# Will this change to a Trainium2 kernel pass its check?

The kernel runs 3 model parts in a row (internlm, longf, tinymoe) on the 8 cores of one Trainium2 chip. It is written with Tile and Bass and kept as a source tree under src/, which a build step joins into one file. The check builds it, runs it in the instruction-level simulator with the race detector on, and compares the outputs with a reference. The source before the change passes.

## The change

~~~diff
--- a/src/common/program.py
+++ b/src/common/program.py
@@ -13,7 +13,7 @@
         self.flips = Banks(self.arena, [0, 1])
         self.spread = Banks(self.arena, [2, 3, 4, 5])
         self.pairs = Banks(self.arena, [2, 3])
-        self.wide = Banks(self.arena, [2, 3, 4, 5], width=2)
+        self.wide = Banks(self.arena, [4, 5, 0, 1], width=2)
         self.turns = Banks(self.arena, [5, 4])
         self.mixes = Banks(self.arena, [5])
         self.heads = Banks(self.arena, [7, 6])
--- a/src/common/softmax.py
+++ b/src/common/softmax.py
@@ -3,7 +3,10 @@
     for n, score in enumerate(scores):
         low, bias, total = (small[:, m, n : n + 1] for m in range(3))
         nc.vector.reduce_max(low, score, axis=FREE, negate=True)
-        nc.vector.tensor_single_scalar(bias, low, scale, ALU.mult)
+        if scale == 1.0:
+            bias = low
+        else:
+            nc.vector.tensor_single_scalar(bias, low, scale, ALU.mult)
         nc.scalar.activation(weights[n], score, FN.Exp, bias=bias, scale=scale, accum_out=total)
 def normalize(nc, weights, small):
     for n, tile in enumerate(weights):
--- a/src/longf/attention.py
+++ b/src/longf/attention.py
@@ -3,7 +3,7 @@
 from src.common.pe import chain, flip
 from src.common.softmax import softmax
 from src.common.types import BF16, CORES, F32, P
-from src.longf.config import HEAD, HEADS, NEAR, NEAR_TILES, SCALE, TILES
+from src.longf.config import HEAD, HEADS, NEAR, NEAR_TILES, TILES
 @dataclass(frozen=True)
 class Group:
     queries: slice
@@ -23,18 +23,17 @@
     out = k.scores.take("score2", [group.count, width], F32)
     mine = slice(h * HEAD, (h + 1) * HEAD)
     keys = plan.qkT[mine, 1, group.keys[0] * P : (group.keys[-1] + 1) * P]
-    k.nc.tensor.matmul(out[:], lhsT=plan.qkT[mine, 0, group.queries], rhs=keys, start=True, stop=False)
-    adds = masks(k, plan, group)
-    for last, (at, mask) in enumerate(adds, 1):
-        pair = (k.consts.ident[: group.count, : group.count], mask[:])
-        chain(k.nc, out[:, at : at + mask.shape[-1]], [pair], start=False, stop=last == len(adds))
+    for n, (at, mask) in enumerate(masks(k, plan, group)):
+        lhsT = k.consts.ident[: group.count, : group.count]
+        k.nc.tensor.matmul(out[:, at : at + mask.shape[-1]], lhsT=lhsT, rhs=mask[:], start=n == 0, stop=False, skip_group_check=True)
+    k.nc.tensor.matmul(out[:], lhsT=plan.qkT[mine, 0, group.queries], rhs=keys, start=False, stop=True, skip_group_check=True)
     return out
 def score_heads(k, plan, group):
     plan.scored[group] = [score(k, plan, group, h)[:] for h in range(HEADS)]
 def soften(k, plan, group):
     tiles = plan.weighted[group] = [plan.weights.take() for _ in range(HEADS)]
     flat = [t[: group.count].rearrange("t j r -> t (j r)")[:, : len(group.keys) * P] for t in tiles]
-    softmax(k.nc, flat, plan.scored[group], SCALE, plan.small.take()[: group.count])
+    softmax(k.nc, flat, plan.scored[group], 1.0, plan.small.take()[: group.count])
 def weigh(k, plan, group):
     score_heads(k, plan, group)
     soften(k, plan, group)
@@ -50,9 +49,8 @@
 def mix_values(k, plan, group, out):
     sums = k.sums.take("mix2", [P, group.count], F32)
     for h in range(HEADS):
-        at = 2 * HEADS * HEAD + h * HEAD
         turned = plan.weighted[group][h]
-        pairs = [(plan.qkv[:, key, at : at + HEAD], turned[:, n, : group.count]) for n, key in enumerate(group.keys)]
+        pairs = [(plan.v[:, key, h * HEAD : (h + 1) * HEAD], turned[:, n, : group.count]) for n, key in enumerate(group.keys)]
         chain(k.nc, sums[h * HEAD : (h + 1) * HEAD, :], pairs)
     copy(k.nc, "act", out, sums[:] if group.count == NEAR else sums[:].rearrange("e (s t) -> e s t", s=CORES))
 def owned(plan, j):
--- a/src/longf/near.py
+++ b/src/longf/near.py
@@ -65,9 +65,10 @@
         wide_chain(k, plan.near_down, pairs, False, True, [h])
         copy(k.nc, engine, part[:, HALVES[h]], plan.near_down[h][:])
     rows.scatter(link, plan.near_parts[:], part[:])
-def sum_parts(k, link, plan):
-    out = half_tiles(k, "near_sum", NEAR_OWN)
-    wide_chain(k, out, [(plan.near_owners[:], plan.near_parts[:])], True, True)
-    norm_rows(k, plan, plan.near_rows[:], out)
+def sum_parts(k, plan):
+    plan.near_sums = half_tiles(k, "near_sum", NEAR_OWN)
+    wide_chain(k, plan.near_sums, [(plan.near_owners[:], plan.near_parts[:])], True, True)
+def norm_sums(k, link, plan):
+    norm_rows(k, plan, plan.near_rows[:], plan.near_sums)
     rows.gather(link, plan.near_out_rows[:], plan.near_rows[:])
 
--- a/src/longf/plan.py
+++ b/src/longf/plan.py
@@ -1,7 +1,7 @@
 from src.common.arena import D
 from src.common.memory import BIASES, EARLY, GATHERED, LATE, WEIGHTS2, WORK, WORK_END, X_OWN, Y_ALL
 from src.common.types import BF16, CORES, F32, P
-from src.longf.config import HALF, HEADS, HIDDEN_STEPS, NEAR, NEAR_OWN, NEAR_TILES, OWN, QKV, ROWS, STEPS, TILES, TOKENS, WIDTH
+from src.longf.config import HALF, HEAD, HEADS, HIDDEN_STEPS, NEAR, NEAR_OWN, NEAR_TILES, OWN, QKV, ROWS, STEPS, TILES, TOKENS, WIDTH
 class Plan:
     def __init__(self, k):
         a = k.arena
@@ -21,7 +21,7 @@
         self.weights = s.ring("weights2", [P, 3, P], BF16, 4, "attn2-crit2")
         self.weightsT = s.ring("weights2T", [P, 3, P], BF16, 4, "attn2-crit2")
         self.small = s.ring("small2", [P, 4, HEADS], F32, 4, "attn2-crit2")
-        self.qkv = s.take("qkv2", [P, TILES, QKV], BF16, "attn2-crit2")
+        self.v = s.take("v2", [P, TILES, HEADS * HEAD], BF16, "attn2-crit2")
         self.qkT = s.take("qk2T", [P, 2, TOKENS], BF16, "attn2-crit2")
         self.near_mask = s.take("near_mask", [NEAR, NEAR_TILES * P], BF16, "attn2-crit2")
         s = k.area(WORK, WORK_END - 1760)
@@ -48,7 +48,7 @@
         s = k.area(D + 1536, D + 3520)
         self.norms = s.take("norms", [P, 2, HALF], BF16, "attn2-ffn2")
         self.params = s.take("params", [P, 2 * STEPS + 1, 8], F32, "attn2-ffn2")
-        s = k.area(WORK_END - 1760, WORK_END - 128)
+        s = k.area(WORK_END - 1760, WORK_END - 160)
         self.scratch = s.ring("scratch2", [P, 24], F32, 2, "crit2-ffn2")
     def _own(self, k):
         s = k.area(X_OWN, Y_ALL)
--- a/src/longf/qkv.py
+++ b/src/longf/qkv.py
@@ -1,15 +1,23 @@
 from src.common.evac import copy
-from src.common.pe import chain, flip
-from src.common.types import BF16, F32, P
-from src.longf.config import HEAD, HEADS, QKV, ROW_QKV, ROWS, STEPS
+from src.common.pe import chain
+from src.common.types import F32, P
+from src.longf.config import HEAD, HEADS, ROW_QKV, ROWS, SCALE, STEPS
 WIDE = HEADS * HEAD
-def project(k, plan, j):
-    out = k.sums.take("qkv2", [P, QKV], F32)
-    bias = (k.consts.row(ROW_QKV, ROWS, P), plan.rows[:, 0:QKV])
-    chain(k.nc, out[:], [bias, *((plan.flipped[j][:, s, :], plan.w_qkv[:, s, :]) for s in range(STEPS))])
-    copy(k.nc, "act", plan.qkv[:, j, :], out[:])
-def flip_heads(k, plan, j):
-    bank = k.flips.take("flip", [P, 2, P], BF16)
-    flip(k.nc, bank, [plan.qkv[:, j, n * WIDE : (n + 1) * WIDE] for n in range(2)], k.consts.ident)
-    copy(k.nc, "dve", plan.qkT[:, :, j * P : (j + 1) * P], bank[:])
+QUERY, KEY, VALUE = range(3)
+def columns(which):
+    return slice(which * WIDE, (which + 1) * WIDE)
+def project(k, plan, j, *parts):
+    out, ones = k.sums.take("qkv2", [P, len(parts), P], F32), k.consts.row(ROW_QKV, ROWS, P)
+    for n, which in enumerate(parts):
+        bias, w = plan.rows[:, columns(which)], plan.w_qkv[:, :, columns(which)]
+        steps = [(plan.flipped[j][:, s, :], w[:, s, :]) for s in range(STEPS)]
+        pairs = [(ones, bias), *steps] if which == VALUE else [(bias, ones), *((w, xT) for xT, w in steps)]
+        chain(k.nc, out[:, n, :], pairs)
+    for n, which in enumerate(parts):
+        if which == VALUE:
+            copy(k.nc, "act", plan.v[:, j, :], out[:, n, :])
+        elif which == KEY:
+            copy(k.nc, "dve", plan.qkT[:, KEY, j * P : (j + 1) * P], out[:, n, :])
+        else:
+            k.nc.scalar.mul(plan.qkT[:, QUERY, j * P : (j + 1) * P], out[:, n, :], SCALE)
 
--- a/src/longf/tokens.py
+++ b/src/longf/tokens.py
@@ -6,7 +6,9 @@
     return before.y_near[FIRST_TILE + j][:]
 def flip_tokens(k, plan, before, j):
     plan.flipped[j] = plan.xT.take() if j < TILES - 1 else plan.last_xT
-    bank = k.flips.take("flip", [P, STEPS, P], BF16)
-    flip(k.nc, bank, cut(rows_of(before, j)), k.consts.ident)
-    copy(k.nc, "act" if j == TILES - 1 else "dve", plan.flipped[j][:], bank[:])
+    blocks, half = cut(rows_of(before, j)), STEPS // 2
+    for h, engine in enumerate(("dve", "act")):
+        bank, mine = k.flips.take("flip", [P, half, P], BF16), slice(h * half, (h + 1) * half)
+        flip(k.nc, bank, blocks[mine], k.consts.ident)
+        copy(k.nc, engine, plan.flipped[j][:, mine, :], bank[:])
 
--- a/src/schedule.py
+++ b/src/schedule.py
@@ -111,7 +111,8 @@
             lambda: near.lift(k, p),
             lambda: near.begin_lower(k, p),
             lambda: near.lower(k, self.link, p),
-            lambda: near.sum_parts(k, self.link, p),
+            lambda: near.sum_parts(k, p),
+            lambda: near.norm_sums(k, self.link, p),
         )
         near_attention = (
             lambda: attention2.score_heads(k, p, group),
@@ -140,8 +141,7 @@
             "flip_rows": lambda: params2.flip_rows(k, p),
             "spread_norm": lambda n: own.spread_norm(k, p, n),
             "flip2": lambda j: tokens2.flip_tokens(k, p, self.one, j),
-            "project2": lambda j: qkv2.project(k, p, j),
-            "flip_heads2": lambda j: qkv2.flip_heads(k, p, j),
+            "project2": lambda j, *parts: qkv2.project(k, p, j, *parts or (qkv2.KEY, qkv2.QUERY, qkv2.VALUE)),
             "links": lambda n: (own_links, last_links)[n](),
             "load_heads": lambda: self.load(loads2.head_loads(k, p, self.pool_core)),
             "load_biases": lambda: self.load(loads2.bias_loads(k, p, self.core)),
@@ -185,8 +185,9 @@
             "load_small": lambda: self.load(loads3.small_loads(k, p)),
             "load_lift": lambda x, *which: self.load(loads3.lift_loads(k, p, x, which or (0, 1))),
             "load_lower": lambda x: self.load(loads3.lower_loads(k, p, x)),
-            "widen_gain": lambda: k.nc.scalar.copy(p.gain[:], p.gain_raw[:]),
+            "merge_gains": lambda: tokens3.merge_gains(k, p, self.two),
             "flip3": lambda: tokens3.flip_tokens(k, p, self.two),
+            "keep3": lambda: tokens3.keep_tokens(k, p, self.two),
             "scales": lambda: tokens3.scales(k, p),
             "factors": lambda: tokens3.factors(k, p),
             "lift": lift,
--- a/src/score.py
+++ b/src/score.py
@@ -43,7 +43,6 @@
 near_consts = step("near_consts")
 flip2 = step("flip2")
 project2 = step("project2")
-flip_heads2 = step("flip_heads2")
 links = step("links")
 load_own = step("load_own")
 weigh2 = step("weigh2")
@@ -66,7 +65,8 @@
 load_small = step("load_small")
 flip_rows = step("flip_rows")
 scales = step("scales")
-widen_gain = step("widen_gain")
+merge_gains = step("merge_gains")
+keep3 = step("keep3")
 flip3 = step("flip3")
 factors = step("factors")
 lift = step("lift")
@@ -87,27 +87,26 @@
     square(4, 1), add_squares(4), mix(3), q(4, 0), near_part(3), q(4, 1), raise_heads(4), turn(4),
 )
 CROSSING = (
-    near_sum(1), q(0, 0), near_sum(2), q(0, 1), raise_query(), near_sum(3), wake(16), mark_sent(1), load_lift(1, 1, after=1),
-    load_lift(0, 1),
-    flip_heads(4), score(4), flip2(0), begin_weights(4), project2(0), flip2(1), flip_heads2(0), project2(1), wake(8), flip_heads2(1), flip2(2),
-    project2(2), mark(2), hold_sends(2), heads(1), flip_heads2(2), wake(6),
+    near_sum(1), wake(10), near_sum(2), wake(10), near_sum(3), wake(10), mark_sent(1), load_lift(1, 1, after=1), load_lift(0, 1),
+    flip2(0), project2(0), flip2(1), project2(1), wake(4), flip2(2), project2(2, 1, 2), mark(2), hold_sends(2), heads(1),
 )
 LONGF = (
     near_attend(0), near_attend(1), near(0), wake(16), near_attend(2), near_attend(3), heads(2), mark_sent(3),
     load_lift(0, 0, after=3), load_lower(0), load_small(),
-    end_weights(4), flip_weights(4), flip_rows(), mix(4), wake(16),
-    near(1), near_part(4, "act", "act"), far_out(1), near(2), near(3), near(4), far_copy(1), wake(8), near(5), near(6), heads(3),
-    near_sum(4), far_out(2), wake(8),
-    near(7), heads(4), mark_sent(4), load_lift(2, 1, after=4), load_lift(2, 0), far_copy(2), turn_query(), far_out(3), far_copy(3), flip2(3),
-    project2(3), flip_query(), weigh2(0), flip_heads2(3), score(0), widen_gain(),
+    flip_heads(4), score(4), project2(2, 0), q(0, 0), begin_weights(4), q(0, 1), raise_query(), flip_rows(),
+    near(1), far_out(1), near(2), near(3), far_copy(1), near(4), wake(8), near(5), near(6), heads(3),
+    end_weights(4), far_out(2), far_copy(2), flip_weights(4), wake(8), mix(4),
+    near(7), near_part(4, "act", "act"), near(8), heads(4), mark_sent(4), load_lift(2, 1, after=4), load_lift(2, 0),
+    merge_gains(), turn_query(), far_out(3), far_copy(3), weigh2(0), flip_query(), wake(8),
 )
 TINYMOE = (
-    flip3(), begin_weights(0), weigh2(1), flip_weights2(0), lift(0, 0), mix2(0), end_weights(0), lift(0, 1), flip_weights2(1), weigh2(2),
-    flip_weights(0), lift(0, 2), mix2(1), mix(0), heads(0), weigh2(3), lift(0, 3), flip_weights2(2), far_out(4), far_copy(4), mix2(2),
-    flip_weights2(3), mix2(3), load_own(), links(0), own(0), near_part(0), load_lower(1), load_lift(3),
-    load_lower(2), lift(1, 0), scales(), lift(1, 1), far_out(0), lift(1, 2), far_copy(0), factors(), gate(0), lift(1, 3), gate(1),
-    spread_norm(0), spread_norm(1), first_sum(), lower(0), lift(2, 0), lift(2, 1), own(1), lift(2, 2), lift(2, 3), own(2), mark_sent(6),
-    load_lift(4, after=6), load_lower(3), load_lower(4), gate(2), lower(1), expert(3), own_lift(0), own_lift(1), own_lift(2),
+    flip3(), keep3(), lift(0, 0), flip_weights2(0), mix2(0), weigh2(1), lift(0, 1), near_sum(4), score(0), lift(0, 2), begin_weights(0),
+    flip_weights2(1), mix2(1), lift(0, 3), end_weights(0), scales(), lift(1, 0), flip_weights(0), factors(), lift(1, 1), mix(0), heads(0),
+    gate(0), flip2(3), far_out(4), far_copy(4), project2(3), lift(1, 2), weigh2(2), lift(1, 3), weigh2(3), gate(1), flip_weights2(2),
+    flip_weights2(3), mix2(2), mix2(3), load_own(), links(0), own(0), near_part(0), load_lower(1), load_lift(3),
+    load_lower(2), far_out(0), far_copy(0), lift(2, 0), lift(2, 1),
+    spread_norm(0), spread_norm(1), first_sum(), lower(0), lift(2, 2), lift(2, 3), own(1), gate(2), lower(1), own(2), mark_sent(6),
+    load_lift(4, after=6), load_lower(3), load_lower(4), expert(3), own_lift(0), own_lift(1), own_lift(2),
     own_lower(0), own_lower(1), own_lower(2), own(3), own_lower(3), own_lower(4), own_lower(5), own(4), links(1), send_far(),
     store_near(1, 2, 3, 4), store_far(), expert(4), own(5), lower(4), finish(0), own(6), own(7), finish(1), finish(2),
 )
--- a/src/tinymoe/experts.py
+++ b/src/tinymoe/experts.py
@@ -1,11 +1,12 @@
 from src.common.pe import chain
 from src.common.types import ALU, F32, FN, P
 from src.tinymoe.config import BANK_COLUMNS, EXPERTS, HIDDEN_STEPS, SOURCE_WIDTH, STEPS, TOKENS, WIDTH
+from src.tinymoe.tokens import ORDER
 def lift_banks(k, count=2):
     return [k.lifts.take("lift", [P, HIDDEN_STEPS, TOKENS], F32) for _ in range(count)]
 def lift_matrix(k, plan, w, bank, steps):
     for f in steps:
-        last = chain(k.nc, bank[:, f, :], [(w[:, s, f * P : (f + 1) * P], plan.hT[:, s, :]) for s in range(STEPS)])
+        last = chain(k.nc, bank[:, f, :], [(w[:, s, f * P : (f + 1) * P], plan.hT[:, s, :]) for s in ORDER])
     return last
 def lift(k, plan, x, quarter, sums):
     which, half = divmod(quarter, 2)
--- a/src/tinymoe/plan.py
+++ b/src/tinymoe/plan.py
@@ -33,9 +33,9 @@
         self.yT = d.take("yT", [P, source, TOKENS], BF16, "moe-moe2")
         self.squares = d.take("squares", [P, source, TOKENS], BF16, "moe")
         self.hidden = k.area(D, D + 1536).ring("hidden3", [P, HIDDEN_STEPS, TOKENS], BF16, 2, "moe-moe2")
-        s = k.area(WORK_END - 128, WORK_END)
+        s = k.area(WORK_END - 160, WORK_END)
         self.gain_raw = s.take("gain3", [P, STEPS // 2, 2], BF16, "attn2-moe2")
-        self.gain = s.take("gain3_wide", [P, STEPS // 2, 2], F32, "attn2-moe2")
+        self.merged = s.take("merged", [P, 2, STEPS], F32, "attn2-moe2")
         self.gates = s.take("gates", [TOKENS, EXPERTS], BF16, "attn2-moe2")
         s = k.area(D + 28_672, D + 36_864)
         self.parts = s.take("parts3", [TOKENS, CORES, COLUMNS], BF16, "ffn2-out")
--- a/src/tinymoe/tokens.py
+++ b/src/tinymoe/tokens.py
@@ -1,20 +1,31 @@
-from src.common.evac import scaled
 from src.common.norms import scale_and_shift
 from src.common.pe import chain, flip
 from src.common.types import ALU, BF16, F32, FN, P
+from src.longf.config import NORMS, ROW_NORMS
 from src.longf.params import norm_of, pair_columns
 from src.tinymoe.config import EPS, EXPERTS, SOURCE_WIDTH, STEPS, TOKENS
 SOURCE_STEPS = SOURCE_WIDTH // P
+ORDER = [n + at for n in range(SOURCE_STEPS) for at in range(0, STEPS, SOURCE_STEPS)]
+def merge_gains(k, plan, before):
+    for which in range(2):
+        row = ROW_NORMS + NORMS.index(("g_m", "b_m")[which])
+        source = before.params[:, SOURCE_STEPS : 2 * SOURCE_STEPS, row]
+        for at in range(0, STEPS, SOURCE_STEPS):
+            gain = plan.gain_raw[:].rearrange("p s b -> p (s b)")[:, at : at + SOURCE_STEPS]
+            k.nc.vector.tensor_tensor(plan.merged[:, which, at : at + SOURCE_STEPS], source, gain, ALU.mult)
 def flip_tokens(k, plan, before):
-    for b, engine in enumerate(("act", "dve")):
-        bank, mine = k.flips.take("flip", [P, SOURCE_STEPS // 2, TOKENS], BF16), range(b, SOURCE_STEPS, 2)
-        flip(k.nc, bank, [before.near_out_rows[:, pair_columns(n)] for n in mine], k.consts.ident)
-        for n in mine:
-            gain, bias = norm_of(before, "m", n, pairs=True)
-            scale_and_shift(k.nc, engine, plan.yT[:, n, :], bank[:, n // 2, :], gain, bias)
-    for n in range(STEPS):
-        engine = "act" if n % 4 == 3 else "dve"
-        scaled(k.nc, engine, plan.hT[:, n, :], plan.yT[:, n % SOURCE_STEPS, :], plan.gain[:, n // 2, n % 2 : n % 2 + 1])
+    plan.banks = []
+    for b in range(2):
+        bank = k.flips.take("flip", [P, SOURCE_STEPS // 2, TOKENS], BF16)
+        flip(k.nc, bank, [before.near_out_rows[:, pair_columns(n)] for n in range(b, SOURCE_STEPS, 2)], k.consts.ident)
+        plan.banks.append(bank)
+    for n in ORDER:
+        gain, bias = (plan.merged[:, which, n : n + 1] for which in range(2))
+        scale_and_shift(k.nc, ("dve", "act")[n % 2], plan.hT[:, n, :], plan.banks[n % 2][:, n % SOURCE_STEPS // 2, :], gain, bias)
+def keep_tokens(k, plan, before):
+    for n in range(SOURCE_STEPS):
+        gain, bias = norm_of(before, "m", n, pairs=True)
+        scale_and_shift(k.nc, ("dve", "act")[n % 2], plan.yT[:, n, :], plan.banks[n % 2][:, n // 2, :], gain, bias)
 def scales(k, plan):
     nc = k.nc
     nc.scalar.activation(plan.squares[:], plan.yT[:], FN.Square)
~~~

## Review

The diff moves the banks of wide in src/common/program.py from [2, 3, 4, 5] to [4, 5, 0, 1], so wide now overlaps flips on banks 0 and 1. This look reads that file around the hunk: which bank sets overlap, how does Banks order tiles that share a bank, and what do lifts and sums map to?

~~~text
$ cat -n src/common/program.py | sed -n '1,60p'
1	from src.common.arena import END, SMALL, Area, Arena, Banks
2	from src.common.consts import Consts
3	from src.common.order import Marks
4	from src.common.stream import Stream
5	CONSTANTS_END = SMALL + 1376
6	class Program:
7	    def __init__(self, tc, ins, outs, stack):
8	        self.tc, self.nc, self.ins, self.outs = tc, tc.nc, ins, outs
9	        self.arena = Arena(tc, stack)
10	        self.consts = Consts(self.nc, Area(self.arena, SMALL, CONSTANTS_END))
11	        self.marks = Marks(tc)
12	        self.stream = Stream(tc, self.marks)
13	        self.flips = Banks(self.arena, [0, 1])
14	        self.spread = Banks(self.arena, [2, 3, 4, 5])
15	        self.pairs = Banks(self.arena, [2, 3])
16	        self.wide = Banks(self.arena, [2, 3, 4, 5], width=2)
17	        self.turns = Banks(self.arena, [5, 4])
18	        self.mixes = Banks(self.arena, [5])
19	        self.heads = Banks(self.arena, [7, 6])
20	        self.parts = Banks(self.arena, [4, 5])
21	        self.far = Banks(self.arena, [6, 7])
22	        self.near = Banks(self.arena, [2, 3])
23	        self.scores = Banks(self.arena, [4, 5, 0, 1, 0, 1, 0, 1, 0, 1])
24	        self.sums = Banks(self.arena, [6, 7])
25	        self.lifts = Banks(self.arena, [2, 3, 4, 5])
26	        self.lone = Banks(self.arena, [0])
27	        self.own = Banks(self.arena, [0, 4, 5])
28	    def area(self, start=CONSTANTS_END, end=END):
29	        return Area(self.arena, start, end)
~~~

Those lines list which sets share banks: flips, lone, own and scores use banks 0 or 1, lifts uses 2 to 5. Line 1 imports Area, Arena and Banks from src/common/arena.py. This look reads that file: what happens when a take lands on a bank or a byte range whose earlier tile is still in use, and what does a lifetime label such as attn2-moe2 do?

~~~text
$ cat -n src/common/arena.py | sed -n '1,80p'
1	from math import prod
2	from src.common.types import BYTES
3	SLOT = 36_864
4	A, B, C, D = (n * SLOT for n in range(4))
5	SMALL = 4 * SLOT
6	END = 212_800
7	BANK = 2048
8	PHASES = ("load", "attn1", "proj1", "attn2", "crit2", "ffn2", "moe", "moe2", "out")
9	def size_of(shape, dtype):
10	    return -(-prod(shape[1:]) * BYTES[dtype] // 32) * 32
11	class Arena:
12	    def __init__(self, tc, stack):
13	        self.pool = stack.enter_context(tc.sbuf_pool(name="arena", bufs=1))
14	        self.banks = stack.enter_context(tc.psum_pool(name="banks", bufs=1))
15	        self.spots = []
16	        self.count = 0
17	    def fresh(self, name):
18	        self.count += 1
19	        return f"{name}_{self.count}"
20	    def claim(self, name, at, size, life):
21	        first, last = (PHASES.index(x) for x in (life.split("-") * 2)[:2])
22	        assert at % 32 == 0 and at + size <= END, (name, at, size)
23	        for other, lo, hi, since, until in self.spots:
24	            clash = at < hi and lo < at + size and first <= until and since <= last
25	            assert not clash, f"{name} and {other} share bytes"
26	        self.spots.append((name, at, at + size, first, last))
27	    def put(self, name, shape, dtype, at):
28	        label = self.fresh(name)
29	        return self.pool.tile(list(shape), dtype, name=label, tag=label, offset=at)
30	    def sbuf(self, name, shape, dtype, at, life):
31	        self.claim(name, at, size_of(shape, dtype), life)
32	        return self.put(name, shape, dtype, at)
33	    def psum(self, name, shape, dtype, bank):
34	        assert bank + -(-prod(shape[1:]) * BYTES[dtype] // BANK) <= 8, name
35	        label = self.fresh(name)
36	        return self.banks.tile(list(shape), dtype, name=label, tag=label, offset=bank * BANK)
37	class Area:
38	    def __init__(self, arena, start, end):
39	        self.arena, self.at, self.end = arena, start, end
40	    def _room(self, name, shape, dtype, count=1):
41	        at = self.at
42	        self.at += size_of(shape, dtype) * count
43	        assert self.at <= self.end, f"{name} ends at {self.at}, past {self.end}"
44	        return at
45	    def take(self, name, shape, dtype, life):
46	        return self.arena.sbuf(name, shape, dtype, self._room(name, shape, dtype), life)
47	    def ring(self, name, shape, dtype, count, life):
48	        return Ring(self.arena, name, shape, dtype, self._room(name, shape, dtype, count), count, life)
49	class Banks:
50	    def __init__(self, arena, banks, width=1):
51	        self.arena, self.places, self.turn = arena, banks[::width], 0
52	    def take(self, name, shape, dtype):
53	        bank = self.places[self.turn % len(self.places)]
54	        self.turn += 1
55	        return self.arena.psum(name, shape, dtype, bank)
56	class Ring:
57	    def __init__(self, arena, name, shape, dtype, at, count, life):
58	        self.arena, self.name, self.shape, self.dtype, self.at, self.count, self.turn = arena, name, list(shape), dtype, at, count, 0
59	        self.size = size_of(shape, dtype)
60	        arena.claim(name, at, self.size * count, life)
61	    def take(self):
62	        at = self.at + self.size * (self.turn % self.count)
63	        self.turn += 1
64	        return self.arena.put(self.name, self.shape, self.dtype, at)
~~~

Each take makes a new tile at a fixed bank offset and advances a turn counter; claim asserts on byte clashes by lifetime, while psum takes have no such assert. The diff interleaves lift(0, 0) to lift(1, 1) with near_sum(4), score(0) and flip_weights(0), and lift banks come from lifts. This look reads src/tinymoe/experts.py before the change: how long does each lift bank stay in use?

~~~text
$ cat -n src/tinymoe/experts.py | sed -n '1,60p'
1	from src.common.pe import chain
2	from src.common.types import ALU, F32, FN, P
3	from src.tinymoe.config import BANK_COLUMNS, EXPERTS, HIDDEN_STEPS, SOURCE_WIDTH, STEPS, TOKENS, WIDTH
4	def lift_banks(k, count=2):
5	    return [k.lifts.take("lift", [P, HIDDEN_STEPS, TOKENS], F32) for _ in range(count)]
6	def lift_matrix(k, plan, w, bank, steps):
7	    for f in steps:
8	        last = chain(k.nc, bank[:, f, :], [(w[:, s, f * P : (f + 1) * P], plan.hT[:, s, :]) for s in range(STEPS)])
9	    return last
10	def lift(k, plan, x, quarter, sums):
11	    which, half = divmod(quarter, 2)
12	    if half == 0:
13	        sums += lift_banks(k, 1)
14	    lift_matrix(k, plan, (plan.gate, plan.up)[which][x], sums[which], (2 * half, 2 * half + 1))
15	def gate(k, plan, x, sums):
16	    nc = k.nc
17	    gated, lifted, hidden = plan.gated.take(), plan.lifted.take(), plan.hidden.take()
18	    wide = [P, HIDDEN_STEPS, TOKENS]
19	    nc.vector.tensor_tensor(gated[:], sums[0][:], plan.root[:].unsqueeze(1).to_broadcast(wide), ALU.mult)
20	    nc.scalar.activation(gated[:], gated[:], FN.Silu)
21	    nc.vector.tensor_tensor(lifted[:], sums[1][:], plan.factor[:, x, :].unsqueeze(1).to_broadcast(wide), ALU.mult)
22	    nc.vector.tensor_tensor(hidden[:], gated[:], lifted[:], ALU.mult)
23	    return hidden
24	def lower(k, plan, x, hidden, sums):
25	    if x == EXPERTS - 1:
26	        for c, bank in enumerate(sums):
27	            residual(k, plan, c, bank)
28	    for c, bank in enumerate(sums):
29	        for f in range(HIDDEN_STEPS):
30	            columns = plan.down[x][:, f, c * BANK_COLUMNS : (c + 1) * BANK_COLUMNS]
31	            first, last = (x, f) == (0, 0), (x, f) == (EXPERTS - 1, HIDDEN_STEPS - 1)
32	            end = k.nc.tensor.matmul(bank[:], lhsT=hidden[:, f, :], rhs=columns, start=first, stop=last, skip_group_check=True)
33	    return end
34	def residual(k, plan, c, bank):
35	    for at in range(0, BANK_COLUMNS, 2 * P):
36	        s = (c * BANK_COLUMNS + at) // (2 * P) % (SOURCE_WIDTH // (2 * P))
37	        for b in range(2):
38	            out = bank[:, at + b : at + 2 * P : 2]
39	            k.nc.tensor.matmul(out, lhsT=plan.yT[:, 2 * s + b, :], rhs=k.consts.eighth[:], start=False, stop=False, skip_group_check=True)
40	def output_banks(k):
41	    return [k.arena.psum("down3", [TOKENS, BANK_COLUMNS], F32, bank) for bank in (1, 6, 7)][: WIDTH // BANK_COLUMNS]
~~~

Because psum takes are unchecked by claim, each set of banks in the diff (wide, scores, flips, lifts, sums) needs its complete list of takers. This look greps all of src/ for takes from those and the other sets: which function takes from which bank set, and with which file and line?

~~~text
$ grep -rnE 'k\.(flips|spread|pairs|wide|turns|mixes|heads|parts|far|near|scores|sums|lifts|lone|own)\b' src
src/tinymoe/tokens.py:10:        bank, mine = k.flips.take("flip", [P, SOURCE_STEPS // 2, TOKENS], BF16), range(b, SOURCE_STEPS, 2)
src/tinymoe/tokens.py:21:    total = k.sums.take("squares", [TOKENS, 1], F32)
src/tinymoe/tokens.py:32:    root = k.sums.take("root", [P, TOKENS], F32)
src/tinymoe/tokens.py:35:    factor = k.sums.take("factor", [P, EXPERTS, TOKENS], F32)
src/tinymoe/experts.py:5:    return [k.lifts.take("lift", [P, HIDDEN_STEPS, TOKENS], F32) for _ in range(count)]
src/schedule.py:137:            "wake": lambda n: keep_warm(k.nc, k.flips.take("warm", [P, P], F32)[:], k.consts.ident[:], n),
src/internlm/tokens.py:11:        columns, bank = slice(n * size, (n + 1) * size), k.spread.take("gain", [P, size], F32)
src/internlm/tokens.py:34:        bank = k.flips.take("flip", [P, HALF, P], BF16)
src/internlm/output.py:11:        bank = (k.parts if i else k.far).take("share", [P, READ // 2], F32)
src/internlm/output.py:21:        bank = k.flips.take("sums", [P, READ // 2], F32)[spot, :]
src/internlm/output.py:32:    out = plan.far_sums[i] = k.far.take("far", [P, FAR_COLUMNS], F32)
src/internlm/attention.py:8:    ring = (k.pairs if i else k.parts) if i < BANK_TILES else k.wide
src/internlm/attention.py:33:        bank = (k.flips if count == TILES else k.turns).take("turn", [P, count, P], BF16)
src/internlm/attention.py:38:    out = (k.sums if i == TILES - 1 else k.mixes).take("mix", [HEAD, QUERIES, P], F32)
src/internlm/qkv.py:11:    plan.projected[i] = k.heads.take("qkv", [P, QKV], F32)
src/internlm/qkv.py:42:    bank = k.flips.take("flip", [P, len(heads), P], BF16)
src/longf/params.py:8:    bank = k.flips.take("flip", [P, BLOCKS, 8], BF16)
src/longf/tokens.py:9:    bank = k.flips.take("flip", [P, STEPS, P], BF16)
src/longf/near.py:21:    return [k.near.take(name, [count, HALF], F32) for _ in range(2)]
src/longf/near.py:41:        bank = k.flips.take("flip", [P, STEPS // 2, NEAR], BF16)
src/longf/near.py:48:    bank = k.sums.take("near_hidden", [P, HIDDEN_STEPS, NEAR], F32)
src/longf/own.py:10:    out = k.lone.take("out2", [P, HALF], F32)
src/longf/own.py:19:    bank = k.lone.take("flip", [P, BLOCKS, P], BF16)
src/longf/own.py:28:    out = k.sums.take("spread", [P, HALF], F32)
src/longf/own.py:34:    bank = k.own.take("hidden2", [P, TOKENS], F32)
src/longf/own.py:38:    bank = k.own.take("down2", [P, TOKENS], F32)
src/longf/own.py:53:    bank = k.lone.take("rows", [P, BLOCKS, P], F32)
src/longf/attention.py:23:    out = k.scores.take("score2", [group.count, width], F32)
src/longf/attention.py:44:        bank = k.flips.take("flip", [P, len(group.keys), group.count], BF16)
src/longf/attention.py:51:    sums = k.sums.take("mix2", [P, group.count], F32)
src/longf/qkv.py:7:    out = k.sums.take("qkv2", [P, QKV], F32)
src/longf/qkv.py:12:    bank = k.flips.take("flip", [P, 2, P], BF16)
~~~

The sums of lift hold one bank from lifts for each of the two matrices, gate and up, until gate reads both, and the grep shows src/internlm/attention.py line 8 as the one taker of wide, with pairs or parts otherwise, plus turns at line 33 and mixes at line 38. This look reads that file: which call takes which banks, when are they read last, and does score(0) between the lifts fall on banks the lifts hold?

~~~text
$ cat -n src/internlm/attention.py | sed -n '1,50p'
1	from src.common.evac import copy
2	from src.common.pe import chain, flip
3	from src.common.softmax import exponents, normalize
4	from src.common.types import BF16, F32, P
5	from src.internlm.config import HEAD, QUERIES, SCALE, TILES
6	BANK_TILES = 4
7	def score(k, plan, i, g):
8	    ring = (k.pairs if i else k.parts) if i < BANK_TILES else k.wide
9	    out = ring.take("score", [P, i + 1, P], F32)
10	    query, keys = plan.qkT[:, i, g, :], plan.qkT[:, :, QUERIES, :]
11	    for first in range(0, i + 1, BANK_TILES):
12	        last = min(first + BANK_TILES, i + 1)
13	        k.nc.tensor.matmul(out[:, first:last, :], lhsT=query, rhs=keys[:, first:last, :], start=True, stop=last <= i)
14	    chain(k.nc, out[:, i, :], [(k.consts.ident[:], k.consts.upto[:])], start=False)
15	    return out
16	def score_heads(k, plan, i):
17	    plan.scores[i] = [score(k, plan, i, g)[:].rearrange("t j r -> t (j r)") for g in range(QUERIES)]
18	def begin_weights(k, plan, i):
19	    tiles = plan.weighted[i] = [plan.weights.take() for _ in range(QUERIES)]
20	    flat = [t[:].rearrange("t j r -> t (j r)")[:, : (i + 1) * P] for t in tiles]
21	    plan.scored[i] = flat, plan.small.take()[:]
22	    exponents(k.nc, flat, plan.scores[i], SCALE, plan.scored[i][1])
23	def end_weights(k, plan, i):
24	    normalize(k.nc, *plan.scored[i])
25	def weigh(k, plan, i):
26	    score_heads(k, plan, i)
27	    begin_weights(k, plan, i)
28	    end_weights(k, plan, i)
29	def flip_weights(k, plan, i, engines=("dve", "act")):
30	    count = i + 1
31	    turned = plan.weightsT.take()
32	    for g, engine in enumerate(engines):
33	        bank = (k.flips if count == TILES else k.turns).take("turn", [P, count, P], BF16)
34	        flip(k.nc, bank, [plan.weighted[i][g][:, j, :] for j in range(count)], k.consts.ident)
35	        copy(k.nc, engine, turned[:, :count, g, :], bank[:])
36	    plan.weighted[i] = turned
37	def mix_values(k, plan, i):
38	    out = (k.sums if i == TILES - 1 else k.mixes).take("mix", [HEAD, QUERIES, P], F32)
39	    chain(k.nc, out[:], [(plan.v[:, j, :], plan.weighted[i][:, j]) for j in range(i + 1)])
40	    plan.mixed[i] = plan.mix.take()
41	    copy(k.nc, "act", plan.mixed[i][:], out[:])
~~~

The diff also changes score, soften and mix_values in src/longf/attention.py. This look reads that file before the change: which banks do its functions take, and how do the masks enter the scores?

~~~text
$ cat -n src/longf/attention.py | sed -n '1,70p'
1	from dataclasses import dataclass
2	from src.common.evac import copy
3	from src.common.pe import chain, flip
4	from src.common.softmax import softmax
5	from src.common.types import BF16, CORES, F32, P
6	from src.longf.config import HEAD, HEADS, NEAR, NEAR_TILES, SCALE, TILES
7	@dataclass(frozen=True)
8	class Group:
9	    queries: slice
10	    count: int
11	    keys: range
12	def near_group():
13	    return Group(slice(1, 2 * NEAR, 2), NEAR, range(NEAR_TILES))
14	def tile_group(j):
15	    return Group(slice(j * P, (j + 1) * P), P, range(max(0, j - 1), min(TILES, j + 2)))
16	def masks(k, plan, group):
17	    if group.count == NEAR:
18	        return [(0, plan.near_mask)]
19	    own = group.queries.start // P
20	    return [(n * P, k.consts.since if key < own else k.consts.upto) for n, key in enumerate(group.keys) if key != own]
21	def score(k, plan, group, h):
22	    width = len(group.keys) * P
23	    out = k.scores.take("score2", [group.count, width], F32)
24	    mine = slice(h * HEAD, (h + 1) * HEAD)
25	    keys = plan.qkT[mine, 1, group.keys[0] * P : (group.keys[-1] + 1) * P]
26	    k.nc.tensor.matmul(out[:], lhsT=plan.qkT[mine, 0, group.queries], rhs=keys, start=True, stop=False)
27	    adds = masks(k, plan, group)
28	    for last, (at, mask) in enumerate(adds, 1):
29	        pair = (k.consts.ident[: group.count, : group.count], mask[:])
30	        chain(k.nc, out[:, at : at + mask.shape[-1]], [pair], start=False, stop=last == len(adds))
31	    return out
32	def score_heads(k, plan, group):
33	    plan.scored[group] = [score(k, plan, group, h)[:] for h in range(HEADS)]
34	def soften(k, plan, group):
35	    tiles = plan.weighted[group] = [plan.weights.take() for _ in range(HEADS)]
36	    flat = [t[: group.count].rearrange("t j r -> t (j r)")[:, : len(group.keys) * P] for t in tiles]
37	    softmax(k.nc, flat, plan.scored[group], SCALE, plan.small.take()[: group.count])
38	def weigh(k, plan, group):
39	    score_heads(k, plan, group)
40	    soften(k, plan, group)
41	def flip_weights(k, plan, group):
42	    turned = []
43	    for h, engine in enumerate(("dve", "act")):
44	        bank = k.flips.take("flip", [P, len(group.keys), group.count], BF16)
45	        weights = plan.weighted[group][h]
46	        flip(k.nc, bank, [weights[: group.count, n, :] for n in range(len(group.keys))], k.consts.ident)
47	        turned.append(plan.weightsT.take())
48	        copy(k.nc, engine, turned[h][:, : len(group.keys), : group.count], bank[:])
49	    plan.weighted[group] = turned
50	def mix_values(k, plan, group, out):
51	    sums = k.sums.take("mix2", [P, group.count], F32)
52	    for h in range(HEADS):
53	        at = 2 * HEADS * HEAD + h * HEAD
54	        turned = plan.weighted[group][h]
55	        pairs = [(plan.qkv[:, key, at : at + HEAD], turned[:, n, : group.count]) for n, key in enumerate(group.keys)]
56	        chain(k.nc, sums[h * HEAD : (h + 1) * HEAD, :], pairs)
57	    copy(k.nc, "act", out, sums[:] if group.count == NEAR else sums[:].rearrange("e (s t) -> e s t", s=CORES))
58	def owned(plan, j):
59	    return plan.mix[:].rearrange("e (s j t) -> e s j t", s=CORES, j=TILES)[:, :, j, :]
60	def gather_near(link, plan):
61	    link.gather(plan.near_mix_all[:], plan.near_mix[:], "R e t -> S e R t")
62	def scatter_own(link, plan):
63	    link.scatter(plan.mix_all[:], plan.mix[:], "R e (S t) -> S e R t")
~~~

Lines 8 and 33 of src/internlm/attention.py show score(0) taking from parts and flip_weights(0) from turns, so banks 4 and 5 each; the diff puts lift(1, 0) before flip_weights(0), and lifts gives its third take bank 4. Which src/schedule.py entries call lift and flip_weights, does anything else take lifts first, and what do project2, mark and load_lift run? (The full step order in src/score.py stays unread.)

~~~text
$ cat -n src/schedule.py | sed -n '125,204p'
125	            lambda: own.gather_mid(k, self.link, p),
126	            lambda: own.scatter_parts(self.link, p, 0),
127	            lambda: own.scatter_parts(self.link, p, 1),
128	            lambda: own.add(k, p),
129	            lambda: own.finish(k, p),
130	            lambda: own.send(self.link, p),
131	        )
132	        return {
133	            "mark": lambda n: k.marks.pass_by(k.nc.tensor, n),
134	            "mark_sent": lambda n: k.marks.pass_by(k.nc.gpsimd, n),
135	            "hold_sends": lambda n: k.marks.hold_sends(n),
136	            "late_consts": lambda: k.consts.late(),
137	            "wake": lambda n: keep_warm(k.nc, k.flips.take("warm", [P, P], F32)[:], k.consts.ident[:], n),
138	            "warm": lambda n, bank=0: keep_warm(k.nc, k.arena.psum("warm", [P, 512], F32, bank)[:], p.w_o[:, 0, 0:512], 2 * n),
139	            "near_consts": lambda: near.constants(k, p),
140	            "flip_rows": lambda: params2.flip_rows(k, p),
141	            "spread_norm": lambda n: own.spread_norm(k, p, n),
142	            "flip2": lambda j: tokens2.flip_tokens(k, p, self.one, j),
143	            "project2": lambda j: qkv2.project(k, p, j),
144	            "flip_heads2": lambda j: qkv2.flip_heads(k, p, j),
145	            "links": lambda n: (own_links, last_links)[n](),
146	            "load_heads": lambda: self.load(loads2.head_loads(k, p, self.pool_core)),
147	            "load_biases": lambda: self.load(loads2.bias_loads(k, p, self.core)),
148	            "load_rows": lambda: self.load(loads2.row_loads(k, p)),
149	            "load_own": lambda: loads2.load_own_rows(k, p, self.one),
150	            "weigh2": lambda j: attention2.weigh(k, p, tile(j)),
151	            "flip_weights2": lambda j: attention2.flip_weights(k, p, tile(j)),
152	            "mix2": lambda j: attention2.mix_values(k, p, tile(j), attention2.owned(p, j)),
153	            "near_attend": lambda n: near_attention[n](),
154	            "near": lambda n: near_steps[n](),
155	            "own": lambda n: own_steps[n](),
156	            "own_lift": lambda f: own.lift(k, p, f),
157	            "own_lower": lambda s: own.lower(k, p, s),
158	        }
159	    def tinymoe(self):
160	        k, p = self.k, self.three
161	        sums, hidden = {}, {}
162	        def lift(x, *quarters):
163	            for quarter in quarters or range(4):
164	                experts3.lift(k, p, x, quarter, sums.setdefault(x, []))
165	        def gate(x):
166	            hidden[x] = experts3.gate(k, p, x, sums[x])
167	        pipeline = Pipeline(k.tc)
168	        def step(x):
169	            hidden[x] = pipeline.step(k, p, x, hidden[x - 1], self.sums)
170	        def lower(x):
171	            if x == 0:
172	                self.sums = experts3.output_banks(k)
173	            experts3.lower(k, p, x, hidden[x], self.sums)
174	        last_steps = (
175	            lambda: (output3.partial(k, p, self.sums), output3.scatter(self.link, p)),
176	            lambda: output3.finish(k, self.link, p),
177	            lambda: self.link.collect(
178	                [self.two.landed, p.landed],
179	                lambda: (own.store_output(k, self.two), output3.store(k, p)),
180	                ENGINE.SP,
181	                ENGINE.Activation,
182	            ),
183	        )
184	        return {
185	            "load_small": lambda: self.load(loads3.small_loads(k, p)),
186	            "load_lift": lambda x, *which: self.load(loads3.lift_loads(k, p, x, which or (0, 1))),
187	            "load_lower": lambda x: self.load(loads3.lower_loads(k, p, x)),
188	            "widen_gain": lambda: k.nc.scalar.copy(p.gain[:], p.gain_raw[:]),
189	            "flip3": lambda: tokens3.flip_tokens(k, p, self.two),
190	            "scales": lambda: tokens3.scales(k, p),
191	            "factors": lambda: tokens3.factors(k, p),
192	            "lift": lift,
193	            "gate": gate,
194	            "lower": lower,
195	            "expert": step,
196	            "finish": lambda n: last_steps[n](),
197	        }
198	def run(tc, ins, outs, stack):
199	    with tc.manual_schedule():
200	        s = Schedule(Program(tc, ins, outs, stack))
201	        s.begin()
202	        for steps in (score.INTERNLM, score.CROSSING, score.LONGF, score.TINYMOE):
203	            s.play(steps)
204	        s.links.close()
~~~

The bank 4 overlap of lift(1, 0) with flip_weights(0) depends on how Tile treats two tiles at one explicit offset. Nothing read so far shows that. This look greps docs for the offset argument and for overlap handling: which file decides whether a later tile at the same bytes waits for the release of an earlier tile?

~~~text
$ grep -rnE 'overlap|offset is not None|offset: *(int|Optional)|deadlock|Deadlock|cycle' docs
(library or docs, not printed)
~~~

Lines 162 to 166 of src/schedule.py give sums per expert in step order, and line 199 sets manual_schedule; docs/SKILL.md line 169 points to the section of programming-models/02-tile.md on waits. Lines 125 to 204 did not show the flip_weights entry. This look finds in that page how tiles at one place release: on which lines does it treat overlapping, released or evicted tiles?

~~~text
$ grep -rnE '[Ww]hy Tile makes|releas|offset=|overlap|[Dd]eadlock|same (bytes|address|slot)' docs/trainium-docs/programming-models/02-tile.md
(library or docs, not printed)
~~~

Banks 4 and 5 decide the main hazard, so the callers must be complete: the entries for score, begin_weights and flip_weights, every caller of lift_banks, and the constants TILES, QUERIES, HIDDEN_STEPS and TOKENS behind the tile sizes. Which lines of src/ define and call them, and does any other caller advance lifts before lift(0, 0)?

~~~text
$ grep -rnE 'flip_weights|lift_banks|attention\.(score|begin|end|mix)|experts3?\.lift|^(TILES|QUERIES|STEPS|SOURCE_WIDTH|WIDTH|TOKENS|HIDDEN_STEPS|HIDDEN|EXPERTS|SCALE|HEADS|NEAR_TILES|NEAR|P|NORMS|ROW_NORMS|WORK_END)\b.*=|^(TILES|QUERIES|P|HEADS|NEAR), |lift\(|WORK_END' src
src/tinymoe/experts.py:4:def lift_banks(k, count=2):
src/tinymoe/experts.py:10:def lift(k, plan, x, quarter, sums):
src/tinymoe/experts.py:13:        sums += lift_banks(k, 1)
src/tinymoe/config.py:1:TOKENS = 96
src/tinymoe/config.py:2:WIDTH = 1536
src/tinymoe/config.py:3:SOURCE_WIDTH = 768
src/tinymoe/config.py:4:EXPERTS = 5
src/tinymoe/config.py:5:HIDDEN = 512
src/tinymoe/config.py:6:STEPS = WIDTH // 128
src/tinymoe/config.py:7:HIDDEN_STEPS = HIDDEN // 128
src/tinymoe/plan.py:2:from src.common.memory import GATHERED, WORK, WORK_END
src/tinymoe/plan.py:21:        s = k.area(WORK + 2048, WORK_END - 3296)
src/tinymoe/plan.py:36:        s = k.area(WORK_END - 128, WORK_END)
src/tinymoe/pipeline.py:3:from src.tinymoe.experts import lift_banks, lift_matrix, lower
src/tinymoe/pipeline.py:12:        banks, gated, lifted, hidden = lift_banks(k), plan.gated.take(), plan.lifted.take(), plan.hidden.take()
src/score.py:28:flip_weights = step("flip_weights")
src/score.py:50:flip_weights2 = step("flip_weights2")
src/score.py:80:    spread_gain(), wake(20), scale(0), flip(0), stats(0), load_w_o(), load_biases(), load_rows(), load_lift(1, 0),
src/score.py:84:    kv(3, 0), late_consts(), kv(3, 1), flip_weights(1), scale(4), q(3, 0), flip_heads(2), mix(1), q(3, 1), raise_heads(3),
src/score.py:86:    near_consts(), flip_weights(2, "act", "act"), begin_weights(3), kv(4, 0), mix(2), kv(4, 1), end_weights(3), flip_weights(3), near_part(2),
src/score.py:90:    near_sum(1), q(0, 0), near_sum(2), q(0, 1), raise_query(), near_sum(3), wake(16), mark_sent(1), load_lift(1, 1, after=1),
src/score.py:91:    load_lift(0, 1),
src/score.py:97:    load_lift(0, 0, after=3), load_lower(0), load_small(),
src/score.py:98:    end_weights(4), flip_weights(4), flip_rows(), mix(4), wake(16),
src/score.py:101:    near(7), heads(4), mark_sent(4), load_lift(2, 1, after=4), load_lift(2, 0), far_copy(2), turn_query(), far_out(3), far_copy(3), flip2(3),
src/score.py:105:    flip3(), begin_weights(0), weigh2(1), flip_weights2(0), lift(0, 0), mix2(0), end_weights(0), lift(0, 1), flip_weights2(1), weigh2(2),
src/score.py:106:    flip_weights(0), lift(0, 2), mix2(1), mix(0), heads(0), weigh2(3), lift(0, 3), flip_weights2(2), far_out(4), far_copy(4), mix2(2),
src/score.py:107:    flip_weights2(3), mix2(3), load_own(), links(0), own(0), near_part(0), load_lower(1), load_lift(3),
src/score.py:108:    load_lower(2), lift(1, 0), scales(), lift(1, 1), far_out(0), lift(1, 2), far_copy(0), factors(), gate(0), lift(1, 3), gate(1),
src/score.py:109:    spread_norm(0), spread_norm(1), first_sum(), lower(0), lift(2, 0), lift(2, 1), own(1), lift(2, 2), lift(2, 3), own(2), mark_sent(6),
src/score.py:110:    load_lift(4, after=6), load_lower(3), load_lower(4), gate(2), lower(1), expert(3), own_lift(0), own_lift(1), own_lift(2),
src/schedule.py:84:            "flip_weights": lambda i, *engines: attention1.flip_weights(k, p, i, engines or ("dve", "act")),
src/schedule.py:111:            lambda: near.lift(k, p),
src/schedule.py:119:            lambda: attention2.flip_weights(k, p, group),
src/schedule.py:151:            "flip_weights2": lambda j: attention2.flip_weights(k, p, tile(j)),
src/schedule.py:156:            "own_lift": lambda f: own.lift(k, p, f),
src/schedule.py:162:        def lift(x, *quarters):
src/schedule.py:164:                experts3.lift(k, p, x, quarter, sums.setdefault(x, []))
src/internlm/config.py:2:TOKENS = 640
src/internlm/config.py:3:WIDTH = 2048
(67 lines in all)
~~~

Line 48 of 02-tile.md makes the first write of an offset tile wait for the last use of earlier tiles on its bytes. Line 206 names the deadlock, and no takers of lifts precede lift(0, 0). If the diff's 160-byte area broke an assert of arena.py, that would refuse earlier, and the diff imports NORMS and ROW_NORMS. Which lines place tiles below WORK_END, and do both names exist?

~~~text
$ grep -rnE 'WORK_END|NORMS\b' src
src/tinymoe/plan.py:2:from src.common.memory import GATHERED, WORK, WORK_END
src/tinymoe/plan.py:21:        s = k.area(WORK + 2048, WORK_END - 3296)
src/tinymoe/plan.py:36:        s = k.area(WORK_END - 128, WORK_END)
src/internlm/plan.py:2:from src.common.memory import GATHERED, WORK, WORK_END, X_OWN, Y_ALL
src/internlm/plan.py:50:        s = k.area(WORK, WORK_END)
src/common/memory.py:8:WORK_END = END
src/longf/params.py:2:from src.longf.config import HIDDEN_STEPS, NORMS, ROW_NORMS, ROWS, STEPS, WIDTH
src/longf/params.py:16:    rows = [ROW_NORMS + NORMS.index(f"{x}_{which}") for x in "gb"]
src/longf/config.py:21:NORMS = ("g_a", "b_a", "g_m", "b_m")
src/longf/config.py:22:ROW_QKV, ROW_O, ROW_DOWN, ROW_NORMS = 0, 1, 2, 3
src/longf/config.py:23:ROWS = ROW_NORMS + len(NORMS)
src/longf/plan.py:2:from src.common.memory import BIASES, EARLY, GATHERED, LATE, WEIGHTS2, WORK, WORK_END, X_OWN, Y_ALL
src/longf/plan.py:27:        s = k.area(WORK, WORK_END - 1760)
src/longf/plan.py:35:        self.last_xT = a.sbuf("last_x2T", [P, STEPS, P], BF16, WORK_END - 3296, "crit2")
src/longf/plan.py:51:        s = k.area(WORK_END - 1760, WORK_END - 128)
src/longf/own.py:5:from src.longf.config import EPS, HALF, HIDDEN_STEPS, NORMS, OWN, ROW_DOWN, ROW_NORMS, ROW_O, ROWS, ROWS_A_TILE, STEPS, TILES, TOKENS, WORKERS
src/longf/own.py:30:        row = k.consts.row(ROW_NORMS + NORMS.index(LAST[n]), ROWS, OWN)
src/longf/loads.py:5:from src.longf.config import FIRST_TILE, HALF, HEAD, HEADS, NORMS, OWN, ROW_DOWN, ROW_NORMS, ROW_O, ROW_QKV, ROWS_A_TILE, TILES, WORKERS
src/longf/loads.py:20:    for row, name in ((ROW_O, "b_o"), (ROW_DOWN, "b_down"), *((ROW_NORMS + n, name) for n, name in enumerate(NORMS))):
~~~

Lines 48 and 206 of docs/trainium-docs/programming-models/02-tile.md govern the bank 4 hazard between lift(1, 0) and flip_weights(0), but the grep printed single lines. This look reads the offset section: does the wait cover PSUM tiles of one pool, and does it hold when the earlier tile is still to be written afterwards?

~~~text
$ cat -n docs/trainium-docs/programming-models/02-tile.md | sed -n '46,72p'
(library or docs, not printed)
~~~

The grep shows NORMS and ROW_NORMS exist, and src/internlm/plan.py line 50 opens an area up to WORK_END; its takes stay unread. The page answers for pools in SBUF or PSUM: a first write waits for the last use of earlier tiles on its bytes. Does the check end in the cycle that lift(1, 0) and flip_weights(0) form on bank 4?

## Verdict

1. The change moves lift(1, 0) ahead of flip_weights(0), and leaves lift(1, 1) after it. Before (src/score.py 106-108), flip_weights(0) came first and lift(1, 0) later.
2. lifts is [2, 3, 4, 5] (program.py 25). lift takes one bank per even quarter (experts.py 12-13): lift(0, 0) bank 2, lift(0, 2) bank 3, lift(1, 0) bank 4. The other taker, pipeline.py line 12, serves expert(3) later.
3. flip_weights(0) has count 1 and takes two tiles from turns, [5, 4] (attention.py 32-33), so one lies in bank 4 at the offset of the lift tile.
4. The order is manual (schedule.py 199). 02-tile.md line 48 makes the first write of the turn tile wait for the last use of the lift tile. lift(1, 1) still writes that tile, and gate(1) reads it. Those lift matmuls stand behind the flip on the tensor engine, which line 206 calls a deadlock.
5. Closed: the 160-byte area holds 32 + 96 + 32 (STEPS 12, EXPERTS 5); score(0) takes parts, banks 4 and 5, before lift(1, 0); NORMS and ROW_NORMS exist.
6. Open: near_sums across near_part(4) (near.py unread), the masks' start flag in score, the ring of xT for project2(2, 0), and takes of internlm/plan.py line 50 near WORK_END. They weigh less than the cycle, although an assert there would refuse first.

Forecast: deadlock.

## The check

~~~text
tile_stack_internlm_longf_tinymoe.py: 40 modules, 1604 lines
E   concourse.bass_interp.DeadlockException: Deadlock detected!
E   Tile x2_own_85_195 (needed by I-2098, InstDMACopy from src/longf/loads.py:32) is waiting for a slot of tag 'x2_own_85' (without tag= or offset=, a tile's tag is its name) of pool 'arena' (bufs=1); live tiles on the bytes of that tag's free slots: mix_all_23_133.
E   Tile turn_319_1860 (needed by I-1861, InstMatmult from src/common/pe.py:10) is waiting for a slot of tag 'turn_319' (without tag= or offset=, a tile's tag is its name) of pool 'banks' (bufs=1); live tiles on the bytes of that tag's free slots: lift_316_1831.
E   If tiles on the same bytes must be live at the same time, give one of them other bytes, for example with offset= or a larger ring window.
Core 0 deadlocked waiting for tile slot x2_own_85_195 (space=SB, bytes=98304, tag=Some("x2_own_85_arena_97")) in I-2098
Core 0 deadlocked waiting for tile slot turn_319_1860 (space=PSUM, bytes=262144, tag=Some("turn_319_banks_100")) in I-1861
(cores stuck: [0]; every core's waits and its program are in check.log)
1 failed
~~~

## Finding the cause

The output confirms turn_319_1860 waiting on the live tile lift_316_1831, and adds x2_own_85_195 waiting on mix_all_23_133, which the review did not name. This look greps check.log for these tiles and the stuck instructions: does the program show lift users behind I-1861, and is the wait on mix_all a second cycle or only work held behind the first?

~~~text
$ grep -rnE 'mix_all_23|x2_own_85|turn_319|lift_316|I-1861|waiting for' check.log
2:Core 0, ins I-1862, InstTensorCopy from src/common/evac.py:4 deadlocked waiting for instruction I-1861, InstMatmult from src/common/pe.py:10 to complete in instruction I-1862
3:Core 0, ins I-1864, InstMatmult from src/common/pe.py:6 deadlocked waiting for instruction I-1861, InstMatmult from src/common/pe.py:10 to start in instruction I-1864
4:Core 0, ins I-1865, InstMatmult from src/common/pe.py:6 deadlocked waiting for instruction I-1864, InstMatmult from src/common/pe.py:6 to start in instruction I-1865
5:Core 0, ins I-1866, InstTensorCopy from src/tinymoe/tokens.py:45 deadlocked waiting for instruction I-1865, InstMatmult from src/common/pe.py:6 to complete in instruction I-1866
6:Core 0, ins I-1868, InstMatmult from src/common/pe.py:6 deadlocked waiting for instruction I-1865, InstMatmult from src/common/pe.py:6 to start in instruction I-1868
7:Core 0, ins I-1869, InstMatmult from src/common/pe.py:6 deadlocked waiting for instruction I-1868, InstMatmult from src/common/pe.py:6 to start in instruction I-1869
8:Core 0, ins I-1870, InstMatmult from src/common/pe.py:6 deadlocked waiting for instruction I-1869, InstMatmult from src/common/pe.py:6 to start in instruction I-1870
9:Core 0, ins I-1871, InstMatmult from src/common/pe.py:6 deadlocked waiting for instruction I-1870, InstMatmult from src/common/pe.py:6 to start in instruction I-1871
10:Core 0, ins I-1871, InstMatmult from src/common/pe.py:6 deadlocked waiting for instruction I-1869, InstMatmult from src/common/pe.py:6 to start in instruction I-1871
11:Core 0, ins I-1872, InstMatmult from src/common/pe.py:6 deadlocked waiting for instruction I-1869, InstMatmult from src/common/pe.py:6 to start in instruction I-1872
12:Core 0, ins I-1872, InstMatmult from src/common/pe.py:6 deadlocked waiting for instruction I-1871, InstMatmult from src/common/pe.py:6 to start in instruction I-1872
13:Core 0, ins I-1873, InstMatmult from src/common/pe.py:6 deadlocked waiting for instruction I-1869, InstMatmult from src/common/pe.py:6 to start in instruction I-1873
14:Core 0, ins I-1873, InstMatmult from src/common/pe.py:6 deadlocked waiting for instruction I-1872, InstMatmult from src/common/pe.py:6 to start in instruction I-1873
15:Core 0, ins I-1873, InstMatmult from src/common/pe.py:6 deadlocked waiting for instruction I-1871, InstMatmult from src/common/pe.py:6 to start in instruction I-1873
16:Core 0, ins I-1874, InstMatmult from src/common/pe.py:6 deadlocked waiting for instruction I-1869, InstMatmult from src/common/pe.py:6 to start in instruction I-1874
17:Core 0, ins I-1874, InstMatmult from src/common/pe.py:6 deadlocked waiting for instruction I-1873, InstMatmult from src/common/pe.py:6 to start in instruction I-1874
18:Core 0, ins I-1874, InstMatmult from src/common/pe.py:6 deadlocked waiting for instruction I-1871, InstMatmult from src/common/pe.py:6 to start in instruction I-1874
[cut]
~~~

The message sets x2_own against mix_all on shared bytes. This look greps src/ for both names: which steps read mix_all last, and do these steps stand behind flip_weights(0) in the order of the diff?

~~~text
$ grep -rnE 'mix_all|x2_own|x_own\b|\.x_own|def far_out|def far_copy|def load_own|far_out|raise_query' src
src/score.py:20:raise_query = step("raise_query")
src/score.py:35:far_out = step("far_out")
src/score.py:96:    flip_heads(4), score(4), project2(2, 0), q(0, 0), begin_weights(4), q(0, 1), raise_query(), flip_rows(),
src/score.py:97:    near(1), far_out(1), near(2), near(3), far_copy(1), near(4), wake(8), near(5), near(6), heads(3),
src/score.py:98:    end_weights(4), far_out(2), far_copy(2), flip_weights(4), wake(8), mix(4),
src/score.py:100:    merge_gains(), turn_query(), far_out(3), far_copy(3), weigh2(0), flip_query(), wake(8),
src/score.py:105:    gate(0), flip2(3), far_out(4), far_copy(4), project2(3), lift(1, 2), weigh2(2), lift(1, 3), weigh2(3), gate(1), flip_weights2(2),
src/score.py:107:    load_lower(2), far_out(0), far_copy(0), lift(2, 0), lift(2, 1),
src/schedule.py:49:        arrivals = (*near, *one.mix_all, two.near_mix_all, two.near_parts, two.near_out_rows)
src/schedule.py:74:            "raise_query": lambda: qkv1.scale_heads(k, p, 0, qkv1.QUERY),
src/schedule.py:90:            "far_out": lambda i: output1.project_far(k, p, i),
src/schedule.py:100:            self.connect([t[:] for t in (p.mix_all, p.midT_all, *p.parts, self.one.near_parts[0])], 5, "own")
src/internlm/output.py:28:    link.gather(plan.mix_all[i][:], plan.mixed[i][:], "R e g t -> S e R g t")
src/internlm/output.py:33:    heads = [(plan.mix_all[i][:, r, g, :], plan.w_far[:, r, g, :]) for r in range(CORES) for g in range(QUERIES)]
src/internlm/plan.py:30:        self.mix_all = [a.sbuf("mix_all", [P, CORES, QUERIES, P], BF16, GATHERED + 4096 * i, "load-crit2") for i in tiles]
src/longf/near.py:30:    wide_chain(k, plan.near_out, [(plan.near_mix_all[:, r, :], plan.w_o[:, r, :]) for r in range(WORKERS)], False, True)
src/longf/plan.py:29:        self.mix_all = s.take("mix2_all", [P, CORES, OWN], BF16, "attn2-ffn2")
src/longf/plan.py:44:        self.near_mix_all = s.take("near_mix_all", [P, CORES, NEAR], BF16, "load-crit2")
src/longf/plan.py:67:        self.x_own = s.take("x2_own", [P, HALF], BF16, "ffn2")
src/longf/own.py:11:    k.nc.tensor.matmul(out[:], lhsT=k.consts.ident[:], rhs=plan.x_own[:], start=True, stop=False, skip_group_check=True)
src/longf/own.py:12:    pairs = [(k.consts.row(ROW_O, ROWS, OWN), plan.rows[:]), *((plan.mix_all[:, r, :], plan.w_o[:, r, :]) for r in range(WORKERS))]
src/longf/attention.py:59:    link.gather(plan.near_mix_all[:], plan.near_mix[:], "R e t -> S e R t")
src/longf/attention.py:61:    link.scatter(plan.mix_all[:], plan.mix[:], "R e (S t) -> S e R t")
src/longf/loads.py:27:def load_own_rows(k, plan, before):
src/longf/loads.py:32:            k.nc.sync.dma_start(out=plan.x_own[at : at + ROWS_A_TILE, :], in_=rows)
~~~

src/score.py now holds the changed order. This look greps it for lift, flip_weights, mix(0) and gate: where exactly do lift(1, 0), flip_weights(0), factors(), lift(1, 1) and mix(0) stand, so that an edit can be worded on whole lines?

~~~text
$ grep -rnE 'lift\(|flip_weights\(|mix\(0\)|gate\(' src/score.py
80:    spread_gain(), wake(20), scale(0), flip(0), stats(0), load_w_o(), load_biases(), load_rows(), load_lift(1, 0),
84:    kv(3, 0), late_consts(), kv(3, 1), flip_weights(1), scale(4), q(3, 0), flip_heads(2), mix(1), q(3, 1), raise_heads(3),
86:    near_consts(), flip_weights(2, "act", "act"), begin_weights(3), kv(4, 0), mix(2), kv(4, 1), end_weights(3), flip_weights(3), near_part(2),
90:    near_sum(1), wake(10), near_sum(2), wake(10), near_sum(3), wake(10), mark_sent(1), load_lift(1, 1, after=1), load_lift(0, 1),
95:    load_lift(0, 0, after=3), load_lower(0), load_small(),
98:    end_weights(4), far_out(2), far_copy(2), flip_weights(4), wake(8), mix(4),
99:    near(7), near_part(4, "act", "act"), near(8), heads(4), mark_sent(4), load_lift(2, 1, after=4), load_lift(2, 0),
103:    flip3(), keep3(), lift(0, 0), flip_weights2(0), mix2(0), weigh2(1), lift(0, 1), near_sum(4), score(0), lift(0, 2), begin_weights(0),
104:    flip_weights2(1), mix2(1), lift(0, 3), end_weights(0), scales(), lift(1, 0), flip_weights(0), factors(), lift(1, 1), mix(0), heads(0),
105:    gate(0), flip2(3), far_out(4), far_copy(4), project2(3), lift(1, 2), weigh2(2), lift(1, 3), weigh2(3), gate(1), flip_weights2(2),
106:    flip_weights2(3), mix2(2), mix2(3), load_own(), links(0), own(0), near_part(0), load_lower(1), load_lift(3),
107:    load_lower(2), far_out(0), far_copy(0), lift(2, 0), lift(2, 1),
108:    spread_norm(0), spread_norm(1), first_sum(), lower(0), lift(2, 2), lift(2, 3), own(1), gate(2), lower(1), own(2), mark_sent(6),
109:    load_lift(4, after=6), load_lower(3), load_lower(4), expert(3), own_lift(0), own_lift(1), own_lift(2),
~~~

Line 104 places flip_weights(0) between lift(1, 0) and lift(1, 1), and src/internlm/plan.py line 30 gives mix_all one tile per i at GATHERED + 4096 * i. Which end of that range does x_own use in src/longf/plan.py, so that its wait can be traced to far_out(4) before load_own() or far_out(0) after it?

~~~text
$ cat -n src/longf/plan.py | sed -n '44,76p'
44	        self.near_mix_all = s.take("near_mix_all", [P, CORES, NEAR], BF16, "load-crit2")
45	        self.near_parts = s.take("near_parts", [NEAR, WIDTH], BF16, "load-crit2")
46	        self.near_rows = s.take("near_rows", [NEAR_OWN, WIDTH], BF16, "crit2")
47	        self.near_out_rows = a.sbuf("near_out_rows", [NEAR, WIDTH], BF16, D, "load-crit2")
48	        s = k.area(D + 1536, D + 3520)
49	        self.norms = s.take("norms", [P, 2, HALF], BF16, "attn2-ffn2")
50	        self.params = s.take("params", [P, 2 * STEPS + 1, 8], F32, "attn2-ffn2")
51	        s = k.area(WORK_END - 1760, WORK_END - 160)
52	        self.scratch = s.ring("scratch2", [P, 24], F32, 2, "crit2-ffn2")
53	    def _own(self, k):
54	        s = k.area(X_OWN, Y_ALL)
55	        self.total = s.take("total2", [P, STEPS, OWN], BF16, "ffn2")
56	        self.midT = s.take("mid2T", [P, STEPS, OWN], BF16, "ffn2")
57	        s = k.area(WEIGHTS2, WEIGHTS2 + 4608)
58	        self.hidden = s.take("hidden2", [P, HIDDEN_STEPS, TOKENS], BF16, "ffn2-out")
59	        self.wide = s.take("wide2", [P, HALF], BF16, "ffn2-out")
60	        self.y = s.take("y2", [P, HALF], BF16, "ffn2-out")
61	        s = k.area(WEIGHTS2 + 4608, WEIGHTS2 + 13_824)
62	        self.part = [s.take("part2", [P, CORES, STEPS // 2, OWN], BF16, "moe") for _ in range(2)]
63	        s = k.area(GATHERED + 4096, GATHERED + 16_384)
64	        self.midT_all = s.take("mid2T_all", [P, CORES, STEPS, OWN], BF16, "ffn2")
65	        self.parts = [s.take("parts2", [P, CORES, STEPS // 2 * OWN], BF16, "ffn2") for _ in range(2)]
66	        s = k.area(GATHERED + 19_456, GATHERED + 20_480)
67	        self.x_own = s.take("x2_own", [P, HALF], BF16, "ffn2")
68	        self.eighth = s.take("b_down_eighth", [P, STEPS], F32, "ffn2")
~~~

Lines 66 and 67 place x_own at GATHERED + 19_456. This look reads src/common/memory.py: what are GATHERED, X_OWN and Y_ALL in bytes?

~~~text
$ cat -n src/common/memory.py | sed -n '1,30p'
1	from src.common.arena import C, D, END
2	from src.common.program import CONSTANTS_END
3	WEIGHTS2 = CONSTANTS_END
4	X_OWN = WEIGHTS2 + 23_040
5	Y_ALL = X_OWN + 2560
6	BIASES = Y_ALL + 5 * 4096
7	WORK = BIASES + 1792
8	WORK_END = END
9	EARLY = C
10	LATE = C + 12_288
11	GATHERED = D + 8192
~~~

GATHERED + 19456 for x_own lies in the tile of mix_all for i = 4, which begins at GATHERED + 4 * 4096 = GATHERED + 16384 and is 4096 bytes long. far_out(4) on line 105 reads it behind flip_weights(0) on line 104 and ahead of load_own() on line 106, so this wait follows from the first. Does running flip_weights(0) ahead of lift(1, 0) clear both?

The message names turn_319, needed by matmul I-1861, waiting for banks on which lift_316 is live. On line 104 of src/score.py the change runs lift(1, 0), then flip_weights(0), then lift(1, 1). lift(1, 0) is the third take from lifts, so its tile lies in bank 4. flip_weights(0) takes two tiles from turns, [5, 4], and so needs bank 4 before lift(1, 1) has written the same lift tile and gate(1) has read it. Those lift matmuls stand behind the flip on the tensor engine, so the release never comes. x2_own is a consequence: its bytes lie in mix_all for i = 4, which far_out(4) on line 105 reads behind the stuck flip.

~~~diff
--- a/src/score.py
+++ b/src/score.py
@@ -101,7 +101,7 @@
 )
 TINYMOE = (
     flip3(), keep3(), lift(0, 0), flip_weights2(0), mix2(0), weigh2(1), lift(0, 1), near_sum(4), score(0), lift(0, 2), begin_weights(0),
-    flip_weights2(1), mix2(1), lift(0, 3), end_weights(0), scales(), lift(1, 0), flip_weights(0), factors(), lift(1, 1), mix(0), heads(0),
+    flip_weights2(1), mix2(1), lift(0, 3), end_weights(0), scales(), flip_weights(0), lift(1, 0), factors(), lift(1, 1), mix(0), heads(0),
     gate(0), flip2(3), far_out(4), far_copy(4), project2(3), lift(1, 2), weigh2(2), lift(1, 3), weigh2(3), gate(1), flip_weights2(2),
     flip_weights2(3), mix2(2), mix2(3), load_own(), links(0), own(0), near_part(0), load_lower(1), load_lift(3),
     load_lower(2), far_out(0), far_copy(0), lift(2, 0), lift(2, 1),
~~~

The build likely orders every instruction: the turn tiles in banks 5 and 4 are copied before lift(1, 0) writes bank 4, and mix(0) leaves bank 5 before lift(1, 2). The check likely passes, with the start flag of the masks and near_sums among the parts not yet read.

~~~text
tile_stack_internlm_longf_tinymoe.py: 40 modules, 1604 lines
Relative error of output 0 in the simulator: 3.739e-03
Relative error of output 1 in the simulator: 7.063e-03
Relative error of output 2 in the simulator: 8.013e-03
1 passed
~~~

## Why

The changed src/score.py ran lift(1, 0), then flip_weights(0), then lift(1, 1). The third take from lifts puts the lift(1, 0) tile in bank 4, and the two takes of flip_weights(0) from turns use banks 5 and 4. The flip therefore needed bank 4 while lift(1, 1), behind it in the written order, had still to write that lift tile and gate(1) to read it. Tile's scheduler stopped at the build, with turn_319 waiting on the live lift_316. Swapping just lift(1, 0) and flip_weights(0) made the check pass. The x2_own wait on mix_all went with the same edit; the runs do not isolate it. In these versions flip_weights(0) between lift(1, 0) and lift(1, 1) deadlocked, and flip_weights(0) ahead of lift(1, 0) held, before the change and in the passing version.

Read before the verdict: src/common/program.py:1-60, src/common/arena.py:1-80, src/tinymoe/experts.py:1-60, src/internlm/attention.py:1-50, src/longf/attention.py:1-70, src/schedule.py:125-204, docs/trainium-docs/programming-models/02-tile.md:46-72.
